# Will this change to a Trainium2 kernel pass its check?

The kernel runs 3 model parts in a row (falcon3, mt5d, qwen306) on the 8 cores of one Trainium2 chip. It is written with Tile and Bass and kept as a source tree under src/, which a build step joins into one file. The check builds it, runs it in the instruction-level simulator with the race detector on, and compares the outputs with a reference. The source before the change passes.

## The change

~~~diff
--- a/src/falcon3/front.py
+++ b/src/falcon3/front.py
@@ -33,7 +33,9 @@
         for t in range(2):
             full = k.pe.transpose(b[:, 256 * m + 128 * t:256 * m + 128 * t + 128], p.x_own[:, t, m::2], k.c.ident[:])
     k.A.wait(k.P.up(full))
-    p.own_done = k.A.up(k.act.copy(p.x_ownT[:], b[:, 0:512].rearrange("p (m n) -> p m n", m=2)))
+    k.V.wait(k.A.up(k.act.copy(p.x_ownT[:], b[:, 0:512].rearrange("p (m n) -> p m n", m=2))))
+    gain = k.c.col("falcon3_g_m").rearrange("p r m -> p (r m)").unsqueeze(2).to_broadcast([128, 2, 256])
+    k.V.up(k.dve.tensor_tensor(p.x_gained[:], p.x_ownT[:], gain, ALU.mult))
 def token_factors(k):
     p, ssq = k.f, None
     k.A.wait(k.c.ones_in)
--- a/src/falcon3/plan.py
+++ b/src/falcon3/plan.py
@@ -12,6 +12,7 @@
         B = a.region("B0"), a.region("B1")
         self.gate, self.up = ([r.take(f"f_{n}{g}", [128, 4, 1024], BF16, (F_FRONT, F_FFN)) for g in range(4)] for r, n in zip(B, ("gate", "up")))
         self.down = a.region("C").take("f_down", [128, 8, 2048], BF16, (F_FFN, M_CO))
+        self.x_gained = a.region("C").take("f_x_gained", [128, 2, 256], F32, (F_FRONT, F_WO2))
         E = a.region("E")
         self.mix_all = [E.take(f"f_mix_all{t}", [128, 8, 256], BF16, (F_ATT, F_WO2)) for t in range(2)]
         self.x1_all = [E.take(f"f_x1_all{t}", [128, 8, 256], BF16, (F_WO, F_FFN2)) for t in range(2)]
--- a/src/falcon3/wo.py
+++ b/src/falcon3/wo.py
@@ -10,10 +10,12 @@
                              start=j == 0 and m == 0, stop=j == 15, skip_group_check=True)
     half = slice(128 * t, 128 * t + 128)
     k.V.wait(k.P.up(mm))
+    at = c.at["falcon3_g_m"][0]
+    for m in range(2):
+        out, src = p.x1g[t][:, 128 * m:128 * m + 128], b[:, 128 * m:128 * m + 128]
+        gained = k.dve.scalar_tensor_tensor(out, src, c.cols[:, m, at:at + 1], p.x_gained[:, m, half], ALU.mult, ALU.add)
+    p.gained = k.V.up(gained)
     p.x1_in = k.V.up(k.dve.tensor_tensor(p.x1f[t][:], b[:, 0:256].rearrange("p (m n) -> p m n", m=2), p.x_ownT[:, :, half], ALU.add))
-    gain = c.col("falcon3_g_m").rearrange("p r m -> p (r m)").unsqueeze(2).to_broadcast([128, 2, 128])
-    k.V.wait(p.x1_in)
-    gained = k.V.up(k.dve.tensor_tensor(p.x1g[t][:].rearrange("p (m n) -> p m n", m=2), p.x1f[t][:], gain, ALU.mult))
     k.A.wait(p.x1_in)
     p.sq_in = k.A.up(k.act.activation(p.sq[t][:], p.x1f[t][:].rearrange("p m n -> p (m n)"), ACT.Square))
 def squares(k):
~~~

## Review

The diff places a new tile f_x_gained in region C for F_FRONT to F_WO2, drops p.own_done, and reorders x1g, x1f and gained. This call follows those names from the diff: which lines in src/ read or write own_done, x_ownT, x1g, x1f, gained, x1_in and place anything in region C?

~~~text
$ grep -rnE 'own_done|x_ownT|x_own\b|x1g|x1f|gained|x1_in|region\("C"\)|F_WO2|F_FRONT|g_m' src
src/schedule.py:56:        k.w.hold_sent(p.x1g[1])
src/schedule.py:123:        p.norm.begin(p.x[:], "mt5d_g_m", p.x_in, p.h)
src/schedule.py:170:        p.norm.begin(p.x[:], "qwen306_g_m", p.x_in, p.h)
src/qwen306/plan.py:10:        C = a.region("C")
src/common/stages.py:1:F_FRONT, F_ATT, F_WO, F_WO2, F_FFN, F_FFN2, F_DOWN, F_DOWN2 = range(8)
src/common/consts.py:4:from src.common.stages import END, F_FRONT
src/common/consts.py:7:LIFE = (F_FRONT, END)
src/common/consts.py:9:ROWS = (("falcon3_g_m", 1), ("mt5d_g_a", 3), ("mt5d_g_c", 3), ("mt5d_g_m", 3), ("qwen306_g_a", 4), ("qwen306_g_m", 4))
src/common/shards.py:6:        "falcon3_w_o": (None, ALL), "falcon3_g_m": (ALL,),
src/mt5d/plan.py:2:from src.common.stages import F_DOWN, F_DOWN2, F_FFN2, F_FRONT, M_CO, M_CROSS, M_FFN, M_OUT, M_QKV, M_SELF, Q_ATT, Q_QKV
src/mt5d/plan.py:11:            setattr(self, n, D.take("m_" + n, [128, 6, 128], BF16, (F_FRONT, M_CROSS)))
src/mt5d/plan.py:13:            setattr(self, n, D.take("m_" + n, [128, 768], BF16, (F_FRONT, M_CO)))
src/mt5d/plan.py:14:        self.ck = D.take("m_ck", [128, 640], BF16, (F_FRONT, M_CROSS))
src/mt5d/plan.py:15:        self.cv = D.take("m_cv", [128, 5, 128], BF16, (F_FRONT, M_CROSS))
src/falcon3/front.py:34:            full = k.pe.transpose(b[:, 256 * m + 128 * t:256 * m + 128 * t + 128], p.x_own[:, t, m::2], k.c.ident[:])
src/falcon3/front.py:36:    p.own_done = k.A.up(k.act.copy(p.x_ownT[:], b[:, 0:512].rearrange("p (m n) -> p m n", m=2)))
src/falcon3/plan.py:2:from src.common.stages import F_ATT, F_DOWN, F_FFN, F_FFN2, F_FRONT, F_WO, F_WO2, M_CO, M_FFN, M_MID, M_OUT, M_QKV, M_SELF, Q_FFN, Q_OUT
src/falcon3/plan.py:3:EARLY = (F_FRONT, F_FRONT)
src/falcon3/plan.py:11:        self.wo = A.take("f_wo", [128, 16, 256], BF16, (F_FRONT, F_WO2))
src/falcon3/plan.py:13:        self.gate, self.up = ([r.take(f"f_{n}{g}", [128, 4, 1024], BF16, (F_FRONT, F_FFN)) for g in range(4)] for r, n in zip(B, ("gate", "up")))
src/falcon3/plan.py:14:        self.down = a.region("C").take("f_down", [128, 8, 2048], BF16, (F_FFN, M_CO))
src/falcon3/plan.py:16:        self.mix_all = [E.take(f"f_mix_all{t}", [128, 8, 256], BF16, (F_ATT, F_WO2)) for t in range(2)]
src/falcon3/plan.py:18:        self.x1_own = E.take("f_x1_own", [128, 8, 64], BF16, (F_WO2, Q_FFN))
src/falcon3/plan.py:26:        self.q, self.k, self.v = (S.take(f"f_{n}", [128, 2, 256], BF16, (F_FRONT, F_ATT)) for n in "qkv")
src/falcon3/plan.py:27:        self.mix = [S.take(f"f_mix{t}", [128, 256], BF16, (F_ATT, F_WO2)) for t in range(2)]
src/falcon3/plan.py:28:        self.x_ownT = S.take("f_x_ownT", [128, 2, 256], BF16, (F_FRONT, F_WO2))
src/falcon3/plan.py:29:        self.rbc = S.take("f_rbc", [128, 256], F32, (F_FRONT, F_FFN2))
src/falcon3/plan.py:30:        self.small = S.take("f_small", [128, 16], F32, (F_FRONT, F_FFN))
src/falcon3/plan.py:38:        self.x1f = [W.take(f"f_x1f{t}", [128, 2, 128], F32, (F_WO, F_FFN)) for t in range(2)]
src/falcon3/plan.py:39:        self.x1g = [W.take(f"f_x1g{t}", [128, 256], BF16, (F_WO, F_FFN)) for t in range(2)]
src/falcon3/plan.py:40:        self.sq = [W.take(f"f_sq{t}", [128, 256], BF16, (F_WO, F_WO2)) for t in range(2)]
src/falcon3/plan.py:47:        self.x_own = a.region("S", 19).take("f_x_own", [128, 2, 256], BF16, (F_FRONT, F_ATT))
src/falcon3/load.py:8:    k.batch[2].load(k.f.x_own, k.f.x_own[:], src[:, :, ds(k.rank * 256, 256)])
src/falcon3/wo.py:13:    p.x1_in = k.V.up(k.dve.tensor_tensor(p.x1f[t][:], b[:, 0:256].rearrange("p (m n) -> p m n", m=2), p.x_ownT[:, :, half], ALU.add))
src/falcon3/wo.py:14:    gain = c.col("falcon3_g_m").rearrange("p r m -> p (r m)").unsqueeze(2).to_broadcast([128, 2, 128])
src/falcon3/wo.py:15:    k.V.wait(p.x1_in)
src/falcon3/wo.py:16:    gained = k.V.up(k.dve.tensor_tensor(p.x1g[t][:].rearrange("p (m n) -> p m n", m=2), p.x1f[t][:], gain, ALU.mult))
src/falcon3/wo.py:17:    k.A.wait(p.x1_in)
src/falcon3/wo.py:18:    p.sq_in = k.A.up(k.act.activation(p.sq[t][:], p.x1f[t][:].rearrange("p m n -> p (m n)"), ACT.Square))
src/falcon3/wo.py:32:    k.G.wait(p.x1_in)
(42 lines in all)
~~~

The grep showed own_done set once at src/falcon3/front.py:36 and read nowhere, f_down in region C over F_FFN to M_CO, and x1g held at src/schedule.py:56. This look, from the wo.py hunk, asks: which bank is b, what guards x1g and x_ownT, and who sends x1g?

~~~text
$ cat -n src/falcon3/wo.py | sed -n '1,60p'
1	from src.common.kernel import ACT, ALU
2	from src.common.tokens import pairs
3	SPREAD = ((0, 0, 120, 0, 0, 24), (0, 120, 8, 5, 0, 8), (1, 0, 16, 5, 8, 16), (1, 16, 48, 6, 0, 24), (1, 64, 64, 0, 24, 8))
4	def run(k, t):
5	    p, c = k.f, k.c
6	    b = k.bank[t]
7	    for m in range(2):
8	        for j in range(16):
9	            mm = k.pe.matmul(b[:, 128 * m:128 * m + 128], p.wo[:, j, pairs(m)], p.mix_all[t][:, j // 2, 128 * (j % 2):128 * (j % 2) + 128],
10	                             start=j == 0 and m == 0, stop=j == 15, skip_group_check=True)
11	    half = slice(128 * t, 128 * t + 128)
12	    k.V.wait(k.P.up(mm))
13	    p.x1_in = k.V.up(k.dve.tensor_tensor(p.x1f[t][:], b[:, 0:256].rearrange("p (m n) -> p m n", m=2), p.x_ownT[:, :, half], ALU.add))
14	    gain = c.col("falcon3_g_m").rearrange("p r m -> p (r m)").unsqueeze(2).to_broadcast([128, 2, 128])
15	    k.V.wait(p.x1_in)
16	    gained = k.V.up(k.dve.tensor_tensor(p.x1g[t][:].rearrange("p (m n) -> p m n", m=2), p.x1f[t][:], gain, ALU.mult))
17	    k.A.wait(p.x1_in)
18	    p.sq_in = k.A.up(k.act.activation(p.sq[t][:], p.x1f[t][:].rearrange("p m n -> p (m n)"), ACT.Square))
19	def squares(k):
20	    p = k.f
21	    b = k.bank[2]
22	    k.P.wait(p.sq_in)
23	    for t in range(2):
24	        for m in range(2):
25	            mm = k.pe.matmul(b[0:1, 128 * t:128 * t + 128], k.c.ones[:, 0:1], p.sq[t][:, 128 * m:128 * m + 128],
26	                             start=t == 0 and m == 0, stop=m == 1, skip_group_check=True)
27	    k.A.wait(k.P.up(mm))
28	    k.A.up(k.act.copy(p.ssq[:], b[0:1, 0:256]))
29	def residual(k):
30	    p = k.f
31	    dst = p.x1b[:].rearrange("p s (m n) -> p m s n", m=2)
32	    k.G.wait(p.x1_in)
33	    for t, lo, n, s, at, w in SPREAD:
34	        for m in range(2):
35	            src = p.x1f[t][:, m, lo:lo + n].rearrange("p (s n) -> p s n", n=w)
36	            last = k.pool.tensor_copy(dst[:, m, s:s + n // w, at:at + w], src)
37	    k.G.up(last)
38	def send(k, t):
39	    k.x.gather(k.f.x1_all[t][:], k.f.x1g[t][:], "R p f -> S p R f")
40	def send_squares(k):
41	    k.x.gather(k.f.ssq_all[:], k.f.ssq[:], "R p f -> S (R p) f")
42	def send_residual(k):
43	    k.x.scatter(k.f.x1_own[:], k.f.x1b[:], "R p S f -> S p R f")
~~~

The bank is k.bank[t], the lines show V waiting on PE before x1f, and send gathers x1g, but no wait is spelled out for the gather. This look, from src/schedule.py:56 in the first grep, asks in which order front, wo, send and the down load run, and what hold_sent covers.

~~~text
$ cat -n src/schedule.py | sed -n '14,80p'
14	    p = k.f
15	    with Section(k):
16	        tables(k, LN_EXP)
17	        k.w.depth = 6
18	        load.x(k)
19	        k.c.make(k)
20	        load.gain(k)
21	        load.turn_rows(k)
22	        k.c.load(k)
23	        k.rank = k.pool.partition_id()
24	        load.own_x(k)
25	        k.c.load_core(k)
26	        load.qkv(k)
27	        k.sp_rank = k.sp.partition_id()
28	        k.head = k.sp_rank % m_config.ACTIVE
29	        load.wo(k)
30	        load.gate_up(k, 0, "gate")
31	        k.c.make_rest(k)
32	        front.run(k, attention.start)
33	        warm(k, 7, 2)
34	        attention.first(k)
35	    attention.send(k, 0)
36	    with Section(k):
37	        attention.second(k)
38	    attention.send(k, 1)
39	    with Section(k):
40	        front.own_x(k)
41	        warm(k, 4, 11)
42	    for t in range(2):
43	        with Section(k):
44	            if t == 0:
45	                k.w.hold_sent(p.mix[1])
46	                load.gate_up(k, 0, "up", 0, 1)
47	            wo.run(k, t)
48	        wo.send(k, t)
49	    with Section(k):
50	        wo.squares(k)
51	        wo.residual(k)
52	        warm(k, 4, 14)
53	    wo.send_squares(k)
54	    wo.send_residual(k)
55	    with Section(k):
56	        k.w.hold_sent(p.x1g[1])
57	        k.w.depth = 4
58	        load.gate_up(k, 0, "up", 1, 2)
59	        load.gate_up(k, 1)
60	        ffn.start(k)
61	        for group in (2, 3):
62	            load.gate_up(k, group)
63	        load.down(k)
64	        ffn.finish(k, lambda: tables(k, SILU))
65	        down.first(k)
66	        down.product(k, (4, 5))
67	        k.w.hold(p.bank_free[0], p.bank_free[1])
68	        m_load.self_attention(k)
69	    down.send(k)
70	def mt5d(k):
71	    p = k.m
72	    with Section(k):
73	        qkv.masks(k)
74	        down.others(k, 6)
75	        down.product(k, (6,))
76	    with Section(k):
77	        tables(k, LN_EXP)
78	        qkv.begin(k, reduce.add_up(k, 0, 4))
79	        down.product(k, (8,), by_dve=True)
80	    qkv.send(k)
~~~

The schedule showed own_x at line 40 in the Section opened at line 39, wo.run at 47, and load.down at 63 after hold_sent(p.x1g[1]). From k.V, Section, hold_sent and region in the lines printed so far, this call asks: where are they and the column lookup c.at defined?

~~~text
$ grep -rnE '^class |def (hold|hold_sent|up|wait|region|take|col|load|gather|make|__enter__|__exit__|own_x|gain|down|warm|load_core)\b|self\.at\b|\.cols\b|self\.bank\b' src
src/qwen306/plan.py:3:class Plan:
src/qwen306/cache.py:2:class Turner:
src/common/warm.py:1:def warm(k, bank, count):
src/common/arena.py:11:class Arena:
src/common/arena.py:17:        self.bank = [nc.alloc_psum_tensor(f"bank{i}", [128, 512], F32) for i in range(8)]
src/common/arena.py:18:        self.tensors = {b.name: b for b in self.bank}
src/common/arena.py:29:    def region(self, name, at=0.0, size=None):
src/common/arena.py:35:class Region:
src/common/arena.py:37:        self.arena, self.at, self.end = arena, at, end
src/common/arena.py:38:    def take(self, name, shape, dtype, live):
src/common/arena.py:39:        t = self.arena.place(name, shape, dtype, self.at, live)
src/common/arena.py:40:        self.at += -(-row_bytes(shape, dtype) // 32) * 32
src/common/arena.py:41:        assert self.at <= self.end, f"{name}: region over by {self.at - self.end}"
src/common/lines.py:1:class Counter:
src/common/lines.py:5:    def up(self, ins, by=1, line=None):
src/common/lines.py:13:class Line(Counter):
src/common/lines.py:17:    def up(self, ins):
src/common/lines.py:23:    def wait(self, *marks):
src/common/lines.py:32:class Engine:
src/common/lines.py:44:class Section:
src/common/lines.py:47:    def __enter__(self):
src/common/lines.py:64:    def __exit__(self, *exc):
src/common/stream.py:3:class Stream:
src/common/stream.py:8:    def load(self, tensor, dst, src):
src/common/stream.py:19:    def hold(self, *marks):
src/common/stream.py:21:    def hold_sent(self, tensor):
src/common/stream.py:29:class Batch:
src/common/stream.py:32:    def load(self, tensor, dst, src):
src/common/consts.py:16:class Consts:
src/common/consts.py:32:        self.cols = take("cols", [128, 4, R + 2], F32)
src/common/consts.py:35:        self.at, at = {}, 0
src/common/consts.py:37:            self.at[name] = (at, at + n)
src/common/consts.py:39:    def col(self, name):
src/common/consts.py:40:        lo, hi = self.at[name]
src/common/consts.py:41:        return self.cols[:, 0:2, lo:hi].rearrange("p m r -> p r m")
src/common/consts.py:43:        return self.cols[:, 2 + j, R + i:R + i + 1]
src/common/consts.py:44:    def load(self, k):
src/common/consts.py:47:            lo, hi = self.at[name]
src/common/consts.py:54:    def load_core(self, k):
src/common/consts.py:58:    def make(self, k):
(55 lines in all)
~~~

The grep put Line.up, Line.wait, Engine and Section in src/common/lines.py, and cols as [128, 4, R + 2] with at[name] a (low, high) pair, so column at of cols[:, m] is in range. This look asks: what does each Section and mark order, and what does leaving a Section require?

~~~text
$ cat -n src/common/lines.py | sed -n '1,80p'
1	class Counter:
2	    def __init__(self, k, name):
3	        self.k, self.sem, self.n, self.base, self.clocks = k, k.tc.alloc_semaphore(name), 0, 0, {}
4	        k.counters.append(self)
5	    def up(self, ins, by=1, line=None):
6	        ins.then_inc(self.sem, by)
7	        self.n += by
8	        self.clocks[self.n] = dict(line.seen)
9	        return self, self.n
10	def implies(mark, other):
11	    (who, n), (c, m) = mark, other
12	    return n >= m if who is c else who.clocks[n].get(c, 0) >= m
13	class Line(Counter):
14	    def __init__(self, k, eng, name):
15	        super().__init__(k, name)
16	        self.eng, self.seen, self.name, self.open = eng, {}, name, set()
17	    def up(self, ins):
18	        mark = super().up(ins, 1, self)
19	        for touched in self.open:
20	            self.k.section.touch(mark, *touched)
21	        self.open = set()
22	        return mark
23	    def wait(self, *marks):
24	        for m in marks:
25	            if m is None:
26	                continue
27	            who, n = m
28	            if n > who.base and n > self.seen.get(who, 0):
29	                self.eng.wait_ge(who.sem, n - who.base)
30	                for c, v in (*who.clocks[n].items(), (who, n)):
31	                    self.seen[c] = max(v, self.seen.get(c, 0))
32	class Engine:
33	    def __init__(self, line):
34	        self.line = line
35	    def __getattr__(self, name):
36	        method, line = getattr(self.line.eng, name), self.line
37	        def call(*args, **kw):
38	            named = (("out" if i == 0 else "", a) for i, a in enumerate(args))
39	            for key, a in (*named, *kw.items()):
40	                if hasattr(a, "tensor"):
41	                    line.open.add((a.tensor.name, key in ("out", "accum_out")))
42	            return method(*args, **kw)
43	        return call
44	class Section:
45	    def __init__(self, k):
46	        self.k, self.done, self.last = k, {}, {}
47	    def __enter__(self):
48	        for c in self.k.counters:
49	            c.base = c.n
50	        self.body = self.k.tc.tile_critical(done=self.done)
51	        self.body.__enter__()
52	        self.k.section = self
53	        return self
54	    def touch(self, mark, name, writes):
55	        who, n = mark
56	        self.last.setdefault((name, writes), {})[who] = n
57	    def marks(self, name):
58	        found = dict(self.last.get((name, True), {}))
59	        if not (found and name in self.k.arena.constants):
60	            for who, n in self.last.get((name, False), {}).items():
61	                found[who] = max(n, found.get(who, 0))
62	        found = list(found.items())
63	        return [m for m in found if not any(implies(o, m) for o in found if o is not m)]
64	    def __exit__(self, *exc):
65	        if exc[0] is None:
66	            for c in self.k.counters:
67	                if c.n > c.base:
68	                    self.done[c.sem, c.n - c.base] = []
69	                assert not getattr(c, "open", None), f"{c.name}: no mark behind the uses of {c.open}"
70	            for name in dict.fromkeys(name for name, _ in self.last):
71	                for who, n in self.marks(name):
72	                    self.done.setdefault((who.sem, n - who.base), []).append(self.k.arena.tensors[name][:])
73	        self.k.section = None
74	        return self.body.__exit__(*exc)
~~~

The Region class and place lie in src/common/arena.py by the last grep, and the diff's take in region C hands them f_x_gained. This look asks: at what offsets does Region put successive tiles, and what is checked or recorded when two lifetimes meet?

~~~text
$ cat -n src/common/arena.py | sed -n '1,60p'
1	from concourse import mybir
2	KIB = 1024
3	REGIONS = {"K": 7, "A": 48, "B0": 32, "B1": 32, "C": 32, "D": 15, "E": 18, "S": 21, "X": 2.5}
4	F32, BF16 = mybir.dt.float32, mybir.dt.bfloat16
5	SIZE = {F32: 4, BF16: 2}
6	def row_bytes(shape, dtype):
7	    size = SIZE[dtype]
8	    for n in shape[1:]:
9	        size *= n
10	    return size
11	class Arena:
12	    def __init__(self, nc):
13	        self.nc, self.total = nc, int(sum(REGIONS.values()) * KIB)
14	        self.base = -(-nc._sbuf_addr_for_side(None) // 32) * 32
15	        self.slab = nc.alloc_sbuf_tensor("slab", [128, self.total], mybir.dt.uint8)
16	        self.taken, self.constants = [], set()
17	        self.bank = [nc.alloc_psum_tensor(f"bank{i}", [128, 512], F32) for i in range(8)]
18	        self.tensors = {b.name: b for b in self.bank}
19	    def place(self, name, shape, dtype, at, live):
20	        end = at + row_bytes(shape, dtype)
21	        assert at % 32 == 0 and end <= self.total, (name, at, end)
22	        for other, lo, hi, span in self.taken:
23	            apart = at >= hi or end <= lo or live[0] > span[1] or span[0] > live[1]
24	            assert apart, f"{name} {at}..{end} {live} meets {other} {lo}..{hi} {span}"
25	        self.taken.append((name, at, end, live))
26	        t = self.nc.alloc_sbuf_tensor_at(name, list(shape), dtype, offset=self.base + at)
27	        self.tensors[t.name] = t
28	        return t
29	    def region(self, name, at=0.0, size=None):
30	        names = list(REGIONS)
31	        start = int(sum(REGIONS[n] for n in names[:names.index(name)]) * KIB)
32	        end = start + int(REGIONS[name] * KIB)
33	        at = start + int(at * KIB)
34	        return Region(self, at, end if size is None else at + int(size * KIB))
35	class Region:
36	    def __init__(self, arena, at, end):
37	        self.arena, self.at, self.end = arena, at, end
38	    def take(self, name, shape, dtype, live):
39	        t = self.arena.place(name, shape, dtype, self.at, live)
40	        self.at += -(-row_bytes(shape, dtype) // 32) * 32
41	        assert self.at <= self.end, f"{name}: region over by {self.at - self.end}"
42	        return t
~~~

Sections fence by tensor, Line.wait follows carried clocks, and place asserts that overlapping bytes have declared lives apart, so a tile that shares bytes with f_x_gained and is live at F_FRONT would be refused. From region in arena.py, this call asks: who else takes from region C, or is placed past its start from another region?

~~~text
$ grep -rnE 'region\(|\.place\(|EARLY|constants' src
src/qwen306/plan.py:6:        B = a.region("B1")
src/qwen306/plan.py:9:        self.kT = a.region("A", 24).take("q_kT", [128, 16, 512], BF16, (M_CO, Q_ATT))
src/qwen306/plan.py:10:        C = a.region("C")
src/qwen306/plan.py:12:        self.sum1 = a.region("X").take("q_sum1", [128, 8, 128], BF16, (M_CO, Q_OUT))
src/qwen306/plan.py:13:        self.sum2 = a.region("B0", 29.5).take("q_sum2", [128, 8, 128], BF16, (M_CO, Q_OUT))
src/qwen306/plan.py:14:        A = a.region("A")
src/qwen306/plan.py:21:        E = a.region("E", 0, 8)
src/qwen306/plan.py:44:        S = a.region("S", 13, 5)
src/common/arena.py:16:        self.taken, self.constants = [], set()
src/common/arena.py:29:    def region(self, name, at=0.0, size=None):
src/common/arena.py:39:        t = self.arena.place(name, shape, dtype, self.at, live)
src/common/lines.py:59:        if not (found and name in self.k.arena.constants):
src/common/consts.py:18:        region = k.arena.region("K")
src/common/consts.py:34:        k.arena.constants |= {t.name for t in vars(self).values() if hasattr(t, "name")}
src/mt5d/plan.py:6:        A = a.region("A", 24, 15)
src/mt5d/plan.py:9:        D = a.region("D")
src/mt5d/plan.py:16:        B = a.region("B0")
src/mt5d/plan.py:31:        S = a.region("S", 4, 4)
src/mt5d/plan.py:40:        S = a.region("S", 13, 8)
src/mt5d/plan.py:46:        S = a.region("S", 13, 8)
src/falcon3/plan.py:3:EARLY = (F_FRONT, F_FRONT)
src/falcon3/plan.py:7:        A = a.region("A")
src/falcon3/plan.py:8:        self.x_rows = A.take("f_x_rows", [128, 2, 2048], BF16, EARLY)
src/falcon3/plan.py:9:        self.xT = A.take("f_xT", [128, 16, 256], BF16, EARLY)
src/falcon3/plan.py:10:        self.wq, self.wk, self.wv = (A.take(f"f_w{n}", [128, 16, 256], BF16, EARLY) for n in "qkv")
src/falcon3/plan.py:12:        B = a.region("B0"), a.region("B1")
src/falcon3/plan.py:14:        self.down = a.region("C").take("f_down", [128, 8, 2048], BF16, (F_FFN, M_CO))
src/falcon3/plan.py:15:        E = a.region("E")
src/falcon3/plan.py:20:        self.part_in = [a.region(r, at).take(f"f_part_in{i}", [128, 8, n], BF16, live) for i, (r, at, n, live) in enumerate((
src/falcon3/plan.py:22:        self.part = [a.region("E", 8 + 2.25 * i).take(f"f_part{i}", [128, 8, n], BF16, (F_DOWN, last)) for i, (n, last) in enumerate((
src/falcon3/plan.py:24:        self.junk = a.region("E", 8).take("f_junk", [128, 2048], BF16, EARLY)
src/falcon3/plan.py:25:        S = a.region("S", 0, 8)
src/falcon3/plan.py:31:        F = a.region("S", 8, 9)
src/falcon3/plan.py:32:        self.t1, self.t2 = (F.take(f"f_t{i}", [128, 2, 256], F32, EARLY) for i in (1, 2))
src/falcon3/plan.py:33:        self.cos, self.sin = (F.take(f"f_{n}", [128, 256], F32, EARLY) for n in ("cos", "sin"))
src/falcon3/plan.py:34:        self.cos_rows, self.sin_rows = (F.take(f"f_{n}_rows", [128, 2, 128], BF16, EARLY) for n in ("cos", "sin"))
src/falcon3/plan.py:35:        self.diag = F.take("f_diag", [128, 2, 128], F32, EARLY)
src/falcon3/plan.py:36:        self.gain, self.gain_raw = F.take("f_gain", [128, 16], F32, EARLY), F.take("f_gain_raw", [128, 16], BF16, EARLY)
src/falcon3/plan.py:37:        W = a.region("S", 8, 8)
src/falcon3/plan.py:44:        T = a.region("S", 17, 4)
(45 lines in all)
~~~

The earlier grep put load, hold, hold_sent and Batch in src/common/stream.py, and src/schedule.py:63 loads f_down over the bytes that the diff gives to f_x_gained. This look asks: which wait stands before a Stream load writes its tensor, and what do hold and hold_sent wait for?

~~~text
$ cat -n src/common/stream.py | sed -n '1,60p'
1	from src.common.lines import Counter
2	DEPTH = 6
3	class Stream:
4	    def __init__(self, k):
5	        self.k, self.line = k, k.S
6	        self.slots = [Counter(k, f"w{i}") for i in range(DEPTH)]
7	        self.depth, self.marks, self.held = 4, [], []
8	    def load(self, tensor, dst, src):
9	        slot = self.slots[len(self.marks) % DEPTH]
10	        self.line.wait((slot, slot.n))
11	        if len(self.marks) >= self.depth:
12	            self.line.wait(self.marks[-self.depth])
13	        mark = slot.up(self.line.eng.dma_start(out=dst, in_=src), 16, self.line)
14	        self.marks.append(mark)
15	        for touched in ((tensor.name, True), *self.held):
16	            self.k.section.touch(mark, *touched)
17	        self.held = []
18	        return mark
19	    def hold(self, *marks):
20	        self.line.wait(*marks)
21	    def hold_sent(self, tensor):
22	        sp = self.line.eng
23	        sp.clobber_nop([sp.lower_ap(tensor[:])])
24	        self.held.append((tensor.name, True))
25	    def hold_for(self, *tensors):
26	        sp = self.line.eng
27	        sp.keepalive_nop([sp.lower_ap(t[:]) for t in tensors])
28	        self.held += [(t.name, False) for t in tensors]
29	class Batch:
30	    def __init__(self, k, name, line):
31	        self.k, self.count, self.tensors, self.line = k, Counter(k, name), set(), line
32	    def load(self, tensor, dst, src):
33	        self.count.up(self.line.eng.dma_start(out=dst, in_=src), 16, self.line)
34	        self.tensors.add(tensor.name)
35	    def close(self):
36	        mark = (self.count, self.count.n)
37	        for name in self.tensors:
38	            self.k.section.touch(mark, name, True)
39	        return mark
~~~

The grep names falcon3/plan.py:14 and qwen306/plan.py:10 for region C; falcon3/plan.py:20 takes a region from a variable r. Line.wait orders loads among themselves; hold_sent is a clobber nop on x1g[1]. This look asks: which regions can r be, and can f_x_gained meet another life?

~~~text
$ cat -n src/falcon3/plan.py | sed -n '1,48p'
1	from src.common.arena import BF16, F32
2	from src.common.stages import F_ATT, F_DOWN, F_FFN, F_FFN2, F_FRONT, F_WO, F_WO2, M_CO, M_FFN, M_MID, M_OUT, M_QKV, M_SELF, Q_FFN, Q_OUT
3	EARLY = (F_FRONT, F_FRONT)
4	class Plan:
5	    def __init__(self, a):
6	        self.ffn_in = {}
7	        A = a.region("A")
8	        self.x_rows = A.take("f_x_rows", [128, 2, 2048], BF16, EARLY)
9	        self.xT = A.take("f_xT", [128, 16, 256], BF16, EARLY)
10	        self.wq, self.wk, self.wv = (A.take(f"f_w{n}", [128, 16, 256], BF16, EARLY) for n in "qkv")
11	        self.wo = A.take("f_wo", [128, 16, 256], BF16, (F_FRONT, F_WO2))
12	        B = a.region("B0"), a.region("B1")
13	        self.gate, self.up = ([r.take(f"f_{n}{g}", [128, 4, 1024], BF16, (F_FRONT, F_FFN)) for g in range(4)] for r, n in zip(B, ("gate", "up")))
14	        self.down = a.region("C").take("f_down", [128, 8, 2048], BF16, (F_FFN, M_CO))
15	        E = a.region("E")
16	        self.mix_all = [E.take(f"f_mix_all{t}", [128, 8, 256], BF16, (F_ATT, F_WO2)) for t in range(2)]
17	        self.x1_all = [E.take(f"f_x1_all{t}", [128, 8, 256], BF16, (F_WO, F_FFN2)) for t in range(2)]
18	        self.x1_own = E.take("f_x1_own", [128, 8, 64], BF16, (F_WO2, Q_FFN))
19	        self.ssq_all = E.take("f_ssq_all", [8, 256], F32, (F_WO, F_FFN))
20	        self.part_in = [a.region(r, at).take(f"f_part_in{i}", [128, 8, n], BF16, live) for i, (r, at, n, live) in enumerate((
21	            ("E", 0, 144, (F_DOWN, M_QKV)), ("A", 40, 368, (M_CO, Q_FFN))))]
22	        self.part = [a.region("E", 8 + 2.25 * i).take(f"f_part{i}", [128, 8, n], BF16, (F_DOWN, last)) for i, (n, last) in enumerate((
23	            (144, M_SELF), (368, Q_FFN)))]
24	        self.junk = a.region("E", 8).take("f_junk", [128, 2048], BF16, EARLY)
25	        S = a.region("S", 0, 8)
26	        self.q, self.k, self.v = (S.take(f"f_{n}", [128, 2, 256], BF16, (F_FRONT, F_ATT)) for n in "qkv")
27	        self.mix = [S.take(f"f_mix{t}", [128, 256], BF16, (F_ATT, F_WO2)) for t in range(2)]
28	        self.x_ownT = S.take("f_x_ownT", [128, 2, 256], BF16, (F_FRONT, F_WO2))
29	        self.rbc = S.take("f_rbc", [128, 256], F32, (F_FRONT, F_FFN2))
30	        self.small = S.take("f_small", [128, 16], F32, (F_FRONT, F_FFN))
31	        F = a.region("S", 8, 9)
32	        self.t1, self.t2 = (F.take(f"f_t{i}", [128, 2, 256], F32, EARLY) for i in (1, 2))
33	        self.cos, self.sin = (F.take(f"f_{n}", [128, 256], F32, EARLY) for n in ("cos", "sin"))
34	        self.cos_rows, self.sin_rows = (F.take(f"f_{n}_rows", [128, 2, 128], BF16, EARLY) for n in ("cos", "sin"))
35	        self.diag = F.take("f_diag", [128, 2, 128], F32, EARLY)
36	        self.gain, self.gain_raw = F.take("f_gain", [128, 16], F32, EARLY), F.take("f_gain_raw", [128, 16], BF16, EARLY)
37	        W = a.region("S", 8, 8)
38	        self.x1f = [W.take(f"f_x1f{t}", [128, 2, 128], F32, (F_WO, F_FFN)) for t in range(2)]
39	        self.x1g = [W.take(f"f_x1g{t}", [128, 256], BF16, (F_WO, F_FFN)) for t in range(2)]
40	        self.sq = [W.take(f"f_sq{t}", [128, 256], BF16, (F_WO, F_WO2)) for t in range(2)]
41	        self.x1b = W.take("f_x1b", [128, 8, 64], BF16, (F_WO, F_FFN))
42	        self.ssq = W.take("f_ssq", [1, 256], F32, (F_WO, F_FFN))
43	        self.diag2 = W.take("f_diag2", [128, 2, 128], F32, (F_WO, F_FFN))
44	        T = a.region("S", 17, 4)
45	        self.p = [T.take(f"f_p{t}", [128, 256], BF16, (F_ATT, F_ATT)) for t in range(2)]
46	        self.pT = [T.take(f"f_pT{t}", [128, 2, 128], BF16, (F_ATT, F_ATT)) for t in range(2)]
47	        self.x_own = a.region("S", 19).take("f_x_own", [128, 2, 256], BF16, (F_FRONT, F_ATT))
48	        self.hid = a.region("S", 0).take("f_hid", [128, 8, 256], BF16, (F_FFN, M_CO))
~~~

Hazards named: f_down loaded over f_x_gained at C; x_gained read by DVE without an explicit wait in wo.run; gained now counted before x1_in. Section passes done to tile_critical at src/common/lines.py:50. This call asks: where do the libraries define tile_critical, clobber_nop and scalar_tensor_tensor?

~~~text
$ grep -rnE 'tile_critical|def clobber_nop|def scalar_tensor_tensor|def _?overlap|critical_done|done:' lib/concourse
(library or docs, not printed)
~~~

plan.py lines 20 to 22 give r as E or A, so f_down at line 14 is the only falcon3 tenant beside f_x_gained, with lives apart. The library grep pointed to lib/concourse/tile_rust.pyi:849. This look asks: which waits does a section get on entry, by address or name, and how are done counts used?

~~~text
$ cat -n lib/concourse/tile_rust.pyi | sed -n '845,924p'
(library or docs, not printed)
~~~

Lines 849 to 855 of tile_rust.pyi show the signature alone, so address or name is still open. This grep of the pages asks: what do they say of done in a tile_critical, of tensors placed by alloc_sbuf_tensor_at over one another, and of clobber_nop?

~~~text
$ grep -rnE 'done=|`done`|alloc_sbuf_tensor_at|clobber_nop|[Oo]verlapping (bytes|tensors|memory)|same (bytes|address)|by address|scalar_tensor_tensor' docs
(library or docs, not printed)
~~~

The grep of docs answered in docs/trainium-docs/programming-models/02-tile.md, lines 147 and 154: with done=, its counts run from section entry, and tensors that alloc_sbuf_tensor_at puts on shared bytes under different names are ordered as aliases at section edges. It gave no argument order for scalar_tensor_tensor. The question for the check: does any named hazard fire?

## Verdict

1. The change writes x_gained = x_ownT * g in own_x, then forms x1g as PSUM * g + x_gained before x1f.
2. Memory: f_x_gained shares region C with f_down. Their lives, F_FRONT to F_WO2 and F_FFN to M_CO, pass the assert at arena.py:24; plan.py:20-21 puts part_in in E and A. arena.py:26 places the two under different names and lines.py:50 passes done=, so Tile orders them as aliases at section edges by 02-tile.md:154. Section.__exit__ lists x_gained under V's mark (lines.py:70-72), and load.down (schedule.py:63) lies in a later Section. This risk weighs most; it is closed.
3. x_ownT: V now waits for the ACT copy inside own_x. The x_gained read in wo.run lies in a later Section, ordered at its edge.
4. Counts: gained becomes V's first mark and x1_in its second in each wo.run Section. ACT waits for x1_in itself; x1g is listed under gained, behind both writes. For the G wait at wo.py:32, the count of x1_in equals V's base in its Section and is not above it, so Line.wait emits nothing, as before.
5. Gain: consts.py:39-41 and the [m, at] column pick the same values. The const loads called at schedule.py:22-31 precede own_x, with none between lines 35 and 47; their bodies were not read, so their order is likely sound.
6. Values: the sum is distributed, so only rounding changes. The argument order of scalar_tensor_tensor was not read and stays open, likely (in0 op scalar) op in1.

Forecast: passes.

## The check

~~~text
tile_stack_falcon3_mt5d_qwen306.py: 41 modules, 1708 lines
Relative error of output 0 in the simulator: 4.502e-03
Relative error of output 1 in the simulator: 7.272e-03
Relative error of output 2 in the simulator: 7.448e-03
1 passed
~~~

## What the pass rests on

The check passed, with relative errors of 4.502e-03, 7.272e-03 and 7.448e-03; it showed no hazard firing and does not name why. The new V.wait on the ACT copy of x_ownT stands ahead of the x_gained multiply in own_x. Does the check fail when that wait alone is taken away?

In src/falcon3/front.py own_x, ACT copies the transposed bank into p.x_ownT and DVE multiplies p.x_ownT by the gain into p.x_gained in the same Section. V.wait on the ACT mark is the one wait written in own_x between that write and that read. The ACT copy itself waits for the PE transposes. Without V.wait, DVE likely reaches the multiply before the copy and reads f_x_ownT while it is unwritten; the ACT mark itself stays.

~~~diff
--- a/src/falcon3/front.py
+++ b/src/falcon3/front.py
@@ -33,7 +33,7 @@
         for t in range(2):
             full = k.pe.transpose(b[:, 256 * m + 128 * t:256 * m + 128 * t + 128], p.x_own[:, t, m::2], k.c.ident[:])
     k.A.wait(k.P.up(full))
-    k.V.wait(k.A.up(k.act.copy(p.x_ownT[:], b[:, 0:512].rearrange("p (m n) -> p m n", m=2))))
+    k.A.up(k.act.copy(p.x_ownT[:], b[:, 0:512].rearrange("p (m n) -> p m n", m=2)))
     gain = k.c.col("falcon3_g_m").rearrange("p r m -> p (r m)").unsqueeze(2).to_broadcast([128, 2, 256])
     k.V.up(k.dve.tensor_tensor(p.x_gained[:], p.x_ownT[:], gain, ALU.mult))
 def token_factors(k):
~~~

The build succeeds and the run stops in the simulator with a bad read: the DVE tensor_tensor in own_x reads f_x_ownT uninitialized or holding another tensor's bytes, likely reported before any RaceCondition between ACT and DVE.

~~~text
tile_stack_falcon3_mt5d_qwen306.py: 41 modules, 1708 lines
E   concourse.bass_interp.WorkerFailure: Worker process crashed during simulation: 1 (exit code 1), 2 (exit code 1), 3 (exit code 1), 4 (exit code 1), 5 (exit code 1), 6 (exit code 1), 7 (exit code 1), 8 (exit code 1)
E   Worker 1 raised RuntimeError: Attempt to read data for sbuf tensor timed_kernel/f_x_ownT_141 (id: 54) accessed memory that's uninitialized [len(self.mem_ids) = 177]
E   caused by RuntimeError: in instruction I-689: OpDebugInfo(OpDebugInfoData { op_name: None, tensorizer_id: None, filename: Some("tile_stack_falcon3_mt5d_qwen306.py"), lineno: Some(88), bass_funcname: Some("common_lines__Engine.__getattr__.<locals>.call"), kernel_name: Some("test_tile_stack_falcon3_mt5d_qwen306:timed_kernel"), 
E   (The other workers' errors are in this exception's `raised`, and on stderr.)
1 failed
~~~

## Why

In own_x of src/falcon3/front.py, ACT copies the transposed bank into f_x_ownT, and DVE then multiplies that tile into f_x_gained in the same Section; V.wait on the ACT mark orders the read after the copy. The changed kernel passed with that wait. With the wait alone removed, Worker 1 read f_x_ownT uninitialized and the run failed, which bears out the wait. No run isolates the sharing of region C by f_x_gained and f_down, or V's mark order in wo.run, where gained now precedes x1_in.

To carry away: in these runs, a DVE read of f_x_ownT in a later Section than the ACT copy held with no V.wait on the copy's mark written in wo.run, while one in the copy's own Section held with that wait and failed without it.

Read before the verdict: src/falcon3/wo.py:1-60, src/schedule.py:14-80, src/common/lines.py:1-80, src/common/arena.py:1-60, src/common/stream.py:1-60, src/falcon3/plan.py:1-48, lib/concourse/tile_rust.pyi:845-924.
